# Will this change to a Trainium2 kernel pass its check?

The kernel runs 3 model parts in a row (pythia410, gru, glmedge) on the 8 cores of one Trainium2 chip. It is written with Tile and Bass and kept as a source tree under src/, which a build step joins into one file. The check builds it, runs it in the instruction-level simulator with the race detector on, and compares the outputs with a reference. The source before the change passes.

## The change

~~~diff
--- a/src/glmedge/attend.py
+++ b/src/glmedge/attend.py
@@ -8,7 +8,7 @@
     pr = dve.mark(dve.eng.tensor_tensor(m.pr[:], m.qT[:], m.kn[:].unsqueeze(2).to_broadcast([P, B, G]), op=ALU.mult))
     bank = ring.take(pe)
     s = bank.f32(2, BG)
-    pe.wait(m.qT_in, *m.kT_ins)
+    pe.wait(m.qT_in, *m.kT_in)
     for b in range(B):
         for j in range(2):
             ins = pe.eng.matmul(s[:, j, G * b:G * b + G], m.kT[:, b, j, :], m.qT[:, b, :], start=True, stop=True)
--- a/src/glmedge/plan.py
+++ b/src/glmedge/plan.py
@@ -19,6 +19,6 @@
     t["wq"] = arena.place("e_wq", (P, KT, 512), BF16, arena.at("p_land"), (4, 9))
     t["wo"] = arena.place("e_wo", (P, KT, 256), BF16, arena.at("p_wup"), (5, 9))
     m = SimpleNamespace(**t)
-    m.kc_in, m.kc_free, m.y2_sent = {}, [None] * 2, ()
+    m.kc_in, m.kc_free, m.kT_in, m.y2_sent = {}, [None] * 2, [], ()
     return m, end
 
--- a/src/glmedge/prepare.py
+++ b/src/glmedge/prepare.py
@@ -34,8 +34,7 @@
     m.kc_free[q % 2] = a = pe.mark(ins)
     lane.wait(a)
     dst = m.kT[:, 4 * q:4 * q + 4].rearrange("p b j s -> p (b j) s")
-    m.kT_in = lane.mark((lane.eng.copy if q % 2 else lane.eng.tensor_copy)(dst, out))
-    m.kT_ins = getattr(m, "kT_ins", []) + [m.kT_in]
-    bank.free = (m.kT_in,)
+    m.kT_in.append(lane.mark((lane.eng.copy if q % 2 else lane.eng.tensor_copy)(dst, out)))
+    bank.free = (m.kT_in[-1],)
     yield 0.5
 
--- a/src/gru/mlp.py
+++ b/src/gru/mlp.py
@@ -60,7 +60,7 @@
     pe.wait(m.hg_in, m.wdn_in)
     hg = m.hg[:, m.hg_turn]
     a = pe.mark(chain(pe, bank.f32(n), [(m.wdn[:, i, :], hg[:, i // 2, i % 2, 0:n]) for i in range(2 * KT)]))
-    dve.wait(a, m.yg_sent, *getattr(m, "y1b_read", ()))
+    dve.wait(a, m.yg_sent, *m.y1b_read)
     y = dve.mark(dve.eng.scalar_tensor_tensor(m.y1b[:, 0:n], bank.f32(n), v.f32("g_b_mdown"), m.x1[:, s0 * B:s1 * B], op0=ALU.add, op1=ALU.add))
     bank.free = (y,)
     if s0 == 0:
--- a/src/gru/plan.py
+++ b/src/gru/plan.py
@@ -14,6 +14,6 @@
     m = SimpleNamespace(**t)
     m.bank_free, m.sent, m.state_in, m.th_free, m.h_in = [None] * 2, [None] * 2, None, None, {}
     m.x1b_sent = m.hid_sent = m.yg_sent = None
-    m.rows_sent, m.turn, m.hg_turn = (), 0, 0
+    m.rows_sent, m.y1b_read, m.turn, m.hg_turn = (), (), 0, 0
     return m, end
 
--- a/src/main.py
+++ b/src/main.py
@@ -6,7 +6,7 @@
 from src.common.banks import Ring, all_banks
 from src.common.exchange import Channel, hello
 from src.common.lanes import Lanes
-from src.common.names import BF16, F32, P
+from src.common.names import BF16, P
 from src.common.point import ToFirst
 from src.common.sections import close, lengths, touched
 from src.common.stream import Stream
@@ -23,7 +23,7 @@
     return p_config.spec() | g_config.spec() | e_config.spec()
 def tile_stack_pythia410_gru_glmedge_kernel(tc, ins, outs):
     nc = tc.nc
-    w = SimpleNamespace(pid=nc.partition_id())
+    w = SimpleNamespace(pid=nc.partition_id(), L=None)
     w.pi, w.gi, w.ei = ({n.removeprefix(c): a for n, a in ins.items() if n.startswith(c)} for c in (p_config.N, g_config.N, e_config.N))
     w.rows_of = {}
     w.y0d = [block(nc, w, 0, outs[0][256 * c:256 * c + 256, :]) for c in range(5)]
@@ -58,7 +58,7 @@
     while more:
         done, before = {}, lengths(tc.nc)
         with tc.tile_critical(done=done):
-            if not hasattr(w, "L"):
+            if w.L is None:
                 start(tc, w)
             rows = next(parts)
             more = not any(d is w.y2d for d in rows)
@@ -75,7 +75,6 @@
             done[fin, 5] = touched(tc.nc, before, tensors)
             done[rows_in, 2] = touched(tc.nc, before, (*w.y0d, *w.y1d, w.y2d))
         with tc.If(w.pid == 0):
-            for k, d in enumerate(rows):
-                queue, longest = (tc.nc.sync, 512) if more else ((tc.nc.sync, tc.nc.scalar)[k % 2], 4096)
-                queue.dma_start(out=w.rows_of[d.name], in_=d[:, :], max_dma_last_dim=longest)
+            for d in rows:
+                tc.nc.sync.dma_start(out=w.rows_of[d.name], in_=d[:, :], max_dma_last_dim=512 if more else 4096)
 
--- a/src/pythia410/loads.py
+++ b/src/pythia410/loads.py
@@ -4,9 +4,7 @@
     cols = (("g_a", 0, 8), ("b_a", 8, 8), ("g_m", 16, 8), ("b_m", 24, 8), ("b_up", 32, 4), ("b_o", 36, 1), ("b_down", 37, 1))
     m.vec_in = [stream.load(m.vecb[:, at:at + n], i[name].rearrange("(p k) -> p k", p=P)) for name, at, n in cols]
 def small(m, stream, i):
-    for a, k in enumerate(("b_q", "b_k", "b_v")):
-        m.brow_in = stream.load(m.brow[:, a, :], i[k].rearrange("(o p) -> o p", o=1))
-        m.brow_ins = getattr(m, "brow_ins", []) + [m.brow_in]
+    m.brow_in = [stream.load(m.brow[:, a, :], i[k].rearrange("(o p) -> o p", o=1)) for a, k in enumerate(("b_q", "b_k", "b_v"))]
     m.csr_in = [stream.load(m.csr[:, a, :], i[k].rearrange("(t p) n -> t (p n)", p=P)) for a, k in enumerate(("cos", "sin"))]
 def tokens(m, stream, i, pid, j):
     x = i["x"].rearrange("(c q) d -> c q d", q=CH)
--- a/src/pythia410/prepare.py
+++ b/src/pythia410/prepare.py
@@ -27,7 +27,7 @@
     dve.wait(*m.vec_in)
     m.vec_ready = dve.mark(dve.eng.tensor_copy(m.vec[:], m.vecb[:]))
     bank = ring.take(pe)
-    pe.wait(k.ready, *m.vec_in, *m.wqkv_in, *m.brow_ins)
+    pe.wait(k.ready, *m.vec_in, *m.wqkv_in, *m.brow_in)
     out = bank.f32(384)
     chain(pe, out, [(m.vecb[:, 8 + j:9 + j].to_broadcast([P, P]), m.wqkv[:, j, :]) for j in range(KT)], last=False)
     a = pe.mark(chain(pe, out, [(k.ones[0:1, :], m.brow[:].rearrange("o a p -> o (a p)"))], first=False))
--- a/src/pythia410/qkv.py
+++ b/src/pythia410/qkv.py
@@ -9,7 +9,7 @@
         t = 2 * c + j
         bank = ring.take(pe)
         pe.wait(m.xT_in[c], m.wqkv_ready)
-        m.wqkv_done = a = pe.mark(chain(pe, bank.f32(384), [(m.xT[c % 2][:, i, j * P:(j + 1) * P], m.wqkv[:, i, :]) for i in range(KT)]))
+        a = pe.mark(chain(pe, bank.f32(384), [(m.xT[c % 2][:, i, j * P:(j + 1) * P], m.wqkv[:, i, :]) for i in range(KT)]))
         s = bank.f32(6, 64)
         dve.wait(a, m.qb_free[j], m.bqkv_in)
         r = dve.mark(add(m.fr[:, j], s[:, 0:4, 0:16], m.bqkv[:, 0:4, 0:16], op=ALU.add))
--- a/src/pythia410/up.py
+++ b/src/pythia410/up.py
@@ -1,5 +1,5 @@
 from math import pi, sqrt
-from src.common.names import ACT, ALU, P
+from src.common.names import ACT, ALU
 from src.common.pe import chain
 from src.pythia410.config import CH, KT
 A = sqrt(2 / pi)
--- a/src/schedule.py
+++ b/src/schedule.py
@@ -50,9 +50,9 @@
     yield from spread(L, p, 0)
     for c in range(5):
         yield from qkv(L, p, k, ring, c)
-        yield from up(L, p, ring, c)
         if c < 4:
             yield from spread(L, p, c + 1)
+        yield from up(L, p, ring, c)
         for t in (2 * c, 2 * c + 1):
             yield from attend.peaks(L, p, k, ring, t)
 def backs(w):
@@ -126,9 +126,9 @@
     e_loads.out_weights(e, S, w.ei, p.xT_done[4])
     yield 0.0
 ORDER = (
-    "NLPFPLPLOP NTFFTFFFFF FFLFFFFFFB BBBBBBBFBB OBLFFFOFFB FFFBBBBBBB BBFFFBBBFB KBBBBLFBFC BFFTFBBBFB BBBBMFGFBG "
-    "KGGLGCFFFF FCFFFTKBGL BRBGKFBLBB FLBGGLBBBB BGRBBGBFRF FBBFBBRBFG BBBFFBRCGF FRRFCFFFBF GFBBRFGBGB BRBBGBFFBB "
-    "GBFBBGRBLF FFBBBBBRFB RBFBRBEGGR FECECFREFF EEFFERFFGE RFBGGFGGBC BRBRRBKBRB BBKGBREEGB E",
+    "NLPFPLPLOP NTFFTFFFFF FFLFFFFFFB BBBBBBBFBB OBLFFFOFFB FFFBBBBBBB BBFFFBBBFB KBBBTBLFBF CBFFFBBBFB BBBBMFGFBG "
+    "KGGGCTFFFF FCFFFKBGBR BGFBBBFBGG LBBBBBGRBB GBFRFFBBFB BRBFGBBLBF FBKRLCGFFR RFCFFFBFGF BBRFGBGBLB RBBGBFFBBG "
+    "BFBBLGRBLF FFBBBBBRFB RBFBRBEGGR FECECFREFF EEFFERFFGE RFBGGFGGBC BRBRRBKBRB BBKGBREEGB E",
     "RBRRBBEBBE BBBBRBBLBR BBBBEBEREC EECRR",
 )
 def parts(w):
~~~

## Review

The change touches the order string and spread/up order in src/schedule.py, along with several small renames and the output queue in src/main.py. This read of the whole upper part of src/schedule.py asks which generators spread and up belong to.

~~~text
$ cat -n src/schedule.py | sed -n '1,80p'
1	from src.common.weave import play, run
2	from src.glmedge import attend as e_attend
3	from src.glmedge import loads as e_loads
4	from src.glmedge import prepare as e_prepare
5	from src.glmedge import project as e_project
6	from src.glmedge.output import output
7	from src.gru import loads as g_loads
8	from src.gru import mlp as g_mlp
9	from src.gru import prepare as g_prepare
10	from src.gru import steps
11	from src.gru.config import GROUPS
12	from src.pythia410 import attend, loads, prepare
13	from src.pythia410.down import down
14	from src.pythia410.ln import norm, send, spread, warm
15	from src.pythia410.qkv import qkv
16	from src.pythia410.total import total
17	from src.pythia410.up import up
18	def begin(w):
19	    L, S, Q, k, p, ring = w.L, w.S, w.Q, w.k, w.p, w.ring
20	    loads.tokens(p, S, w.pi, w.pid, 0)
21	    loads.tokens(p, S, w.pi, w.pid, 1)
22	    loads.qkv_weights(p, S, w.pi)
23	    loads.vectors(p, Q, w.pi)
24	    loads.small(p, Q, w.pi)
25	    warm(L, k, ring)
26	    run(norm(L, p, k, ring, w.X, 0))
27	    send(p, w.X, 0)
28	def prepares(w):
29	    L, k, p, ring = w.L, w.k, w.p, w.ring
30	    prepare.qkv(L, p, k, ring)
31	    yield 0.0
32	    prepare.angles(L, p, k, ring)
33	    yield 0.0
34	    prepare.up(L, p, ring)
35	    yield 0.0
36	    prepare.constants(L, p, k)
37	    yield 0.0
38	def others(w):
39	    L, k, v, g, e = w.L, w.k, w.v, w.g, w.e
40	    e_prepare.tables(L, e)
41	    g_loads.vectors(v, w.S, w.gi, w.pid)
42	    e_loads.vectors(v, w.S, w.ei)
43	    e_loads.angles(e, w.S, w.ei)
44	    yield 0.0
45	    v.turn(L, w.ring.take(L.pe), k.ident, k.ready)
46	    yield from g_prepare.state(L, g, v, k, w.ring)
47	    yield from e_prepare.rotation(L, e, k)
48	def fronts(w):
49	    L, p, k, ring = w.L, w.p, w.k, w.ring
50	    yield from spread(L, p, 0)
51	    for c in range(5):
52	        yield from qkv(L, p, k, ring, c)
53	        yield from up(L, p, ring, c)
54	        if c < 4:
55	            yield from spread(L, p, c + 1)
56	        for t in (2 * c, 2 * c + 1):
57	            yield from attend.peaks(L, p, k, ring, t)
58	def backs(w):
59	    L, p, k, ring = w.L, w.p, w.k, w.ring
60	    for c in range(5):
61	        for f in (attend.shift, attend.weights, attend.mix):
62	            for t in (2 * c, 2 * c + 1):
63	                yield from f(L, p, k, ring, t)
64	        yield from attend.turn_mix(L, p, k, ring, c)
65	        yield from down(L, p, ring, w.X, c)
66	def late_sends(w):
67	    for c in range(1, 5):
68	        send(w.p, w.X, c, w.p.recv_in[c - 3] if c > 2 else w.p.land_in[0])
69	        yield 0.0
70	def close(w):
71	    for c in range(5):
72	        yield from total(w.L, w.p, w.k, w.ring, w.X, w.S, c, w.y0d)
73	def gru_steps(w):
74	    for c in range(4):
75	        yield from steps.drive(w.L, w.g, w.k, w.p.xg, w.p.xg_in, c)
76	        for s in (2 * c, 2 * c + 1):
77	            yield from steps.step(w.L, w.g, w.X, s)
78	def gru_rows(w):
79	    L, g, ring = w.L, w.g, w.ring
80	    for n, (s0, s1) in enumerate(GROUPS):
~~~

This read of the lower part of src/schedule.py asks which letter stands for which generator.

~~~text
$ cat -n src/schedule.py | sed -n '81,141p'
81	        if n != 3:
82	            yield from g_mlp.project(L, g, w.v, ring, w.X, w.p.odd, s0, s1)
83	        yield from g_mlp.norm(L, g, w.k, ring, s0, s1)
84	        yield from g_mlp.widen(L, g, ring, w.X, s0, s1)
85	        if n == 2:
86	            yield from g_mlp.project(L, g, w.v, ring, w.X, w.p.odd, *GROUPS[3])
87	        yield from g_mlp.narrow(L, g, w.v, w.k, ring, w.X, w.S, w.y1d[n], w.e.yg[:], s0, s1)
88	def glm_keys(w):
89	    for q in range(6):
90	        yield from e_prepare.keys(w.L, w.e, w.k, w.ring, q)
91	def glm(w):
92	    L, e, k, ring = w.L, w.e, w.k, w.ring
93	    yield from e_project.rms(L, e, w.v, k, ring, w.pid, w.g.yg_in)
94	    yield from e_project.project(L, e, ring)
95	    yield from e_project.rotate(L, e, k, ring)
96	    yield from e_attend.scores(L, e, k, ring)
97	    yield from e_attend.soft(L, e, k, ring)
98	    yield from e_attend.mix(L, e, ring, w.X)
99	    yield from output(L, e, k, ring, w.X, w.S, w.pid, w.y2d)
100	def later_loads(w):
101	    S, p, g, e = w.S, w.p, w.g, w.e
102	    S.lane.wait(p.xs_in[0])
103	    S.longest = 512
104	    loads.up_weights(p, S, w.pi)
105	    S.lane.wait(p.land_in[0])
106	    yield 0.0
107	    loads.down_weights(p, S, w.pi)
108	    yield 0.0
109	    g_loads.recurrent(g, S, w.gi, w.pid)
110	    yield 0.0
111	    loads.columns(p, S, w.pi, w.pid)
112	    for q in range(2):
113	        e_loads.keys(e, S, w.ei, q)
114	    yield 0.0
115	    g_loads.mlp(g, S, w.gi)
116	    yield 0.0
117	    for q in range(2, 6):
118	        e_loads.keys(e, S, w.ei, q)
119	        yield 0.0
120	    e_loads.kv_weights(e, S, w.ei)
121	    yield 0.0
122	    e_loads.values(e, S, w.ei)
123	    yield 0.0
124	    e_loads.q_weights(e, S, w.ei, p.xT_in[4], p.xT_done[3])
125	    yield 0.0
126	    e_loads.out_weights(e, S, w.ei, p.xT_done[4])
127	    yield 0.0
128	ORDER = (
129	    "NLPFPLPLOP NTFFTFFFFF FFLFFFFFFB BBBBBBBFBB OBLFFFOFFB FFFBBBBBBB BBFFFBBBFB KBBBBLFBFC BFFTFBBBFB BBBBMFGFBG "
130	    "KGGLGCFFFF FCFFFTKBGL BRBGKFBLBB FLBGGLBBBB BGRBBGBFRF FBBFBBRBFG BBBFFBRCGF FRRFCFFFBF GFBBRFGBGB BRBBGBFFBB "
131	    "GBFBBGRBLF FFBBBBBRFB RBFBRBEGGR FECECFREFF EEFFERFFGE RFBGGFGGBC BRBRRBKBRB BBKGBREEGB E",
132	    "RBRRBBEBBE BBBBRBBLBR BBBBEBEREC EECRR",
133	)
134	def parts(w):
135	    chains = dict(P=prepares(w), N=norm(w.L, w.p, w.k, w.ring, w.X, 1), F=fronts(w), B=backs(w), C=close(w), T=late_sends(w), O=others(w), G=gru_steps(w), R=gru_rows(w),
136	                  M=g_prepare.mlp(w.L, w.g, w.v, w.ring), K=glm_keys(w), E=glm(w), L=later_loads(w))
137	    begin(w)
138	    play(chains, ORDER[0])
139	    yield *w.y0d[0:4], *w.y1d[0:2]
140	    play(chains, ORDER[1])
141	    yield w.y0d[4], *w.y1d[2:5], w.y2d
~~~

Lines 48 to 71, 100 to 127 and 128 to 141 showed the letters: F fronts, B backs, T late_sends, L later_loads, K glm_keys. The change moves spread before up and moves T and L. What do norm, send and spread wait for in src/pythia410/ln.py?

~~~text
$ cat -n src/pythia410/ln.py | sed -n '1,46p'
1	from src.common.names import ALU, BF16, P
2	from src.common.pe import turn
3	from src.pythia410.config import EPS, KT, D
4	def norm(L, m, k, ring, X, j):
5	    pe, act, dve = L.pe, L.act, L.dve
6	    e, n = dve.eng, (P, 32)[j]
7	    x = m.xin[0:n, j, :]
8	    dve.wait(*m.x_in[j])
9	    e.bn_stats(m.st[0:n, j, 0, :], x[:, 0:512])
10	    a = dve.mark(e.bn_stats(m.st[0:n, j, 1, :], x[:, 512:1024]))
11	    dve.wait(a)
12	    a = dve.mark(e.bn_aggr(m.mv[0:n, j, :], m.st[0:n, j].rearrange("p a s -> p (a s)")))
13	    dve.wait(a)
14	    a = dve.mark(e.tensor_scalar(m.rs[0:n, j:j + 1], m.mv[0:n, j, 1:2], EPS, None, op0=ALU.add))
15	    dve.wait(a)
16	    a = dve.mark(e.reciprocal(m.rs[0:n, j:j + 1], m.rs[0:n, j:j + 1]))
17	    act.wait(a)
18	    a = act.mark(act.eng.sqrt(m.rs[0:n, j:j + 1], m.rs[0:n, j:j + 1]))
19	    dve.wait(a)
20	    a = dve.mark(e.tensor_scalar(m.xh[0:n, j, :], x, m.mv[0:n, j, 0:1], m.rs[0:n, j:j + 1], op0=ALU.subtract, op1=ALU.mult))
21	    yield 0.0
22	    bank = ring.take(pe)
23	    pe.wait(a, k.ready)
24	    tx = bank.bf16(BF16, KT, n)
25	    for i in range(KT):
26	        ins = turn(pe, tx[:, i, :], m.xh[0:n, j, i:D:KT], k.ident)
27	    m.xh_done[j] = b = pe.mark(ins)
28	    act.wait(b)
29	    for i, c in enumerate(range(4) if j == 0 else (4,)):
30	        m.xs_in[c] = act.mark(act.eng.copy(m.xs[:, c], tx[:, :, 32 * i:32 * i + 32]))
31	    bank.free = (m.xs_in[c],)
32	    yield 0.3
33	def warm(L, k, ring):
34	    bank = ring.take(L.pe)
35	    L.pe.wait(k.ready)
36	    for _ in range(16):
37	        ins = L.pe.eng.matmul(bank.f32(4, P), k.ident[:], k.ones[:].unsqueeze(1).to_broadcast([P, 4, P]), start=True, stop=True)
38	    bank.free = (L.pe.mark(ins),)
39	def send(m, X, c, *after):
40	    m.land_in[c], _ = X.xhat.gather(m.land[:, c % 3], m.xs[:, c], "R p k t -> S p R k t", m.xs_in[c], *after)
41	def spread(L, m, c):
42	    dve = L.dve
43	    dve.wait(m.land_in[c], m.xT_done.get(c - 2))
44	    dst = m.xT[c % 2][:].rearrange("p k (r t) -> p r k t", t=32)
45	    m.xT_in[c] = dve.mark(dve.eng.tensor_copy(dst, m.land[:, c % 3]))
46	    yield 0.0
~~~

Lines 48 to 71 of src/schedule.py showed that fronts runs qkv, up and spread per chunk, and the change puts spread before up. What does up in src/pythia410/up.py read of xT and mark or wait on?

~~~text
$ cat -n src/pythia410/up.py | sed -n '1,34p'
1	from math import pi, sqrt
2	from src.common.names import ACT, ALU, P
3	from src.common.pe import chain
4	from src.pythia410.config import CH, KT
5	A = sqrt(2 / pi)
6	def up(L, m, ring, c):
7	    pe, act, dve = L.pe, L.act, L.dve
8	    for hh in range(2):
9	        bank = ring.take(pe)
10	        s = bank.f32(2, CH)
11	        pe.wait(m.xT_in[c], m.wup_ready)
12	        for a in range(2):
13	            h = 2 * hh + a
14	            ins = chain(pe, s[:, a, :], [(m.wup[:, i, h:512:4], m.xT[c % 2][:, i, :]) for i in range(KT)])
15	            if a == 0:
16	                yield 1.0
17	        done = pe.mark(ins)
18	        m.xT_done[c] = done
19	        y, q, t = m.xb[:, hh], m.sq[:, hh], m.tn[:, hh]
20	        act.wait(done, m.xb_free[hh])
21	        for f, o in ((ACT.Identity, y), (ACT.Square, q)):
22	            for a in range(2):
23	                ins = act.eng.activation(o[:, a, :], s[:, a, :], f, bias=m.bup[:, 2 * hh + a:2 * hh + a + 1], scale=0.5)
24	        e = act.mark(ins)
25	        bank.free = (e,)
26	        dve.wait(e)
27	        x = dve.mark(dve.eng.tensor_scalar(q, q, 8 * 0.044715 * A, 2 * A, op0=ALU.mult, op1=ALU.add))
28	        dve.wait(x)
29	        x = dve.mark(dve.eng.tensor_tensor(q, q, y, op=ALU.mult))
30	        act.wait(x)
31	        x = act.mark(act.eng.activation(t, q, ACT.Tanh))
32	        dve.wait(x, m.hid_free[c % 2])
33	        m.xb_free[hh] = m.hid_in[c] = dve.mark(dve.eng.scalar_tensor_tensor(m.hid[:, c % 2, 2 * hh:2 * hh + 2, :], t, 1.0, y, op0=ALU.add, op1=ALU.mult))
34	        yield 1.0
~~~

Lines 51 to 57 of src/schedule.py showed qkv before up and spread in each chunk, and the patch drops wqkv_done in qkv. What does src/pythia410/qkv.py wait for, and what does it set?

~~~text
$ cat -n src/pythia410/qkv.py | sed -n '1,32p'
1	from src.common.names import ALU, BF16, P
2	from src.common.pe import chain, turn
3	from src.pythia410.config import KT
4	from src.pythia410.rope import rope
5	def qkv(L, m, k, ring, c):
6	    pe, act, dve = L.pe, L.act, L.dve
7	    add, ready = dve.eng.tensor_tensor, []
8	    for j in range(2):
9	        t = 2 * c + j
10	        bank = ring.take(pe)
11	        pe.wait(m.xT_in[c], m.wqkv_ready)
12	        m.wqkv_done = a = pe.mark(chain(pe, bank.f32(384), [(m.xT[c % 2][:, i, j * P:(j + 1) * P], m.wqkv[:, i, :]) for i in range(KT)]))
13	        s = bank.f32(6, 64)
14	        dve.wait(a, m.qb_free[j], m.bqkv_in)
15	        r = dve.mark(add(m.fr[:, j], s[:, 0:4, 0:16], m.bqkv[:, 0:4, 0:16], op=ALU.add))
16	        q = dve.mark(add(m.qb[:, j, :, 16:64], s[:, 0:4, 16:64], m.bqkv[:, 0:4, 16:64], op=ALU.add))
17	        m.v_in[t] = dve.mark(add(m.va[:, t, :, 0:64], s[:, 4:6, :], m.bqkv[:, 4:6, :], op=ALU.add))
18	        bank.free = (m.v_in[t],)
19	        ready.append((q, rope(L.pool, m, t, j, r)))
20	        yield 1.5
21	    for j in range(2):
22	        t = 2 * c + j
23	        bank = ring.take(pe)
24	        pe.wait(*ready[j])
25	        tq = bank.bf16(BF16, 4, P)
26	        for i in range(4):
27	            ins = turn(pe, tq[0:64, i, :], m.qb[:, j, i, :], k.ident)
28	        m.qb_free[j] = b = pe.mark(ins)
29	        act.wait(b)
30	        m.qk_in[t] = act.mark(act.eng.copy(m.qk[0:64, :, t * P:(t + 1) * P], tq[0:64]))
31	        bank.free = (m.qk_in[t],)
32	        yield 0.25
~~~

The order string in src/schedule.py is handed to play at lines 138 and 140. How does play in src/common/weave.py consume the string, and does it refuse a generator left unfinished or played too often?

~~~text
$ cat -n src/common/weave.py | sed -n '1,7p'
1	def run(*stages):
2	    for s in stages:
3	        for _ in s:
4	            pass
5	def play(chains, order):
6	    for letter in order.replace(" ", ""):
7	        next(chains[letter], None)
~~~

Lines 6 and 7 of weave.py showed that play takes one step for each letter, and finished chains are skipped by the None default. Line 43 of ln.py showed spread waiting on xT_done of c - 2, and lines 124 and 126 of schedule.py read xT_in and xT_done entries when L is played. Lines 100 to 127 of schedule.py showed which loads each L step issues. Which tiles do the functions of src/glmedge/loads.py fill, and which waits stand before each?

~~~text
$ cat -n src/glmedge/loads.py | sed -n '1,19p'
1	from src.common.names import P
2	def vectors(v, stream, i):
3	    v.load(stream, "e_g_a", i["g_a"][:])
4	def angles(m, stream, i):
5	    m.cs_in = [stream.load(m.csb[r:64:2, a:a + 1], i[k].rearrange("o n -> n o"), m.cs_clear)
6	               for a, k in enumerate(("cos", "sin")) for r in range(2)]
7	def keys(m, stream, i, q):
8	    src = i["k_past"].rearrange("b o (s j) e -> s (b o) j e", s=P)[:, 4 * q:4 * q + 4]
9	    m.kc_in[q] = stream.load(m.kc[:, q % 2], src, m.kc_free[q % 2])
10	def values(m, stream, i):
11	    src = i["v_past"].rearrange("b o (s j) e -> s (b o) j e", s=P)
12	    m.vc_in = [stream.load(m.vc[:, 12 * a:12 * a + 12], src[:, 12 * a:12 * a + 12]) for a in range(2)]
13	def kv_weights(m, stream, i):
14	    m.wkv_in = [stream.load(m.wkv[:, :, a * P:(a + 1) * P], i[k].rearrange("(k p) c -> p k c", p=P)) for a, k in enumerate(("w_k", "w_v"))]
15	def q_weights(m, stream, i, *free):
16	    src = i["w_q"].rearrange("(k p) c -> p k c", p=P)
17	    m.wq_in = [stream.load(m.wq[:, 8 * a:8 * a + 8, :], src[:, 8 * a:8 * a + 8, :], *free, longest=1024) for a in range(2)]
18	def out_weights(m, stream, i, *free):
19	    m.wo_in = stream.load(m.wo[:], i["w_o"].rearrange("(k p) c -> p k c", p=P), *free)
~~~

The number of yields in each stage decides where the letters fall. How many yields does each stage of src/pythia410/attend.py have, and what does it wait on?

~~~text
$ cat -n src/pythia410/attend.py | sed -n '1,80p'
1	from src.common.names import ACT, ALU, AX, BF16, P
2	from src.common.pe import turn
3	from src.pythia410.config import SCALE
4	def peaks(L, m, k, ring, t):
5	    pe, dve, j, ts = L.pe, L.dve, t % 2, slice(t * P, (t + 1) * P)
6	    nk = (t + 1) * P
7	    n_c = -(-nk // 512)
8	    for h in range(2):
9	        for c in range(n_c):
10	            n = min(512, nk - c * 512)
11	            bank = ring.take(pe)
12	            s = bank.f32(n)
13	            pe.wait(m.qk_in[t])
14	            ins = pe.eng.matmul(s, m.qk[0:64, h, ts], m.qk[0:64, 2 + h, c * 512:c * 512 + n], start=True, stop=(c < n_c - 1))
15	            if c == n_c - 1:
16	                ins = pe.eng.matmul(s[:, n - P:n], k.ident[:], k.mask[:, 0, :], start=False, stop=True)
17	            a = pe.mark(ins)
18	            dve.wait(a, m.nm_free[j])
19	            if n_c == 1:
20	                b = dve.mark(dve.eng.tensor_reduce(m.nm[:, j, h:h + 1], s, axis=AX.X, op=ALU.max, negate=True))
21	            else:
22	                b = dve.mark(dve.eng.tensor_reduce(m.mx[:, j, h, c:c + 1], s, axis=AX.X, op=ALU.max))
23	            bank.free = (b,)
24	            if n_c > 1 and c == n_c - 1:
25	                dve.wait(b)
26	                b = dve.mark(dve.eng.tensor_reduce(m.nm[:, j, h:h + 1], m.mx[:, j, h, 0:n_c], axis=AX.X, op=ALU.max, negate=True))
27	            m.nm_in[t] = b
28	            yield 0.03 + n * 0.0005
29	def shift(L, m, k, ring, t):
30	    pe, act, j, ts = L.pe, L.act, t % 2, slice(t * P, (t + 1) * P)
31	    bank = ring.take(pe)
32	    pe.wait(m.nm_in[t])
33	    out = bank.bf16(BF16, P)[64:66, :]
34	    m.nm_free[j] = a = pe.mark(turn(pe, out, m.nm[:, j, :], k.ident))
35	    act.wait(a)
36	    m.nm_in[t] = act.mark(act.eng.copy(m.qk[64:66, 0:2, ts], out.unsqueeze(1).to_broadcast([2, 2, P])))
37	    bank.free = (m.nm_in[t],)
38	    yield 0.07
39	def weights(L, m, k, ring, t):
40	    pe, act, ts = L.pe, L.act, slice(t * P, (t + 1) * P)
41	    for h in range(2):
42	        slot = 2 * (t % 2) + h
43	        for j0 in range(0, t + 1, 4):
44	            jn = min(4, t + 1 - j0)
45	            bank = ring.take(pe)
46	            s = bank.f32(jn, P)
47	            pe.wait(m.nm_in[t], m.ones_in)
48	            for j in range(j0, j0 + jn):
49	                ins = pe.eng.matmul(s[:, j - j0, :], m.qk[0:66, 2 + h, j * P:(j + 1) * P], m.qk[0:66, h, ts], start=True, stop=(j != t))
50	                if j == t:
51	                    ins = pe.eng.matmul(s[:, j - j0, :], k.ident[:], k.mask[:, 1, :], start=False, stop=True)
52	            a = pe.mark(ins)
53	            act.wait(a, m.pT_free[slot], m.xh_done[0], m.xh_done[1])
54	            m.pT_in[slot] = act.mark(act.eng.activation(m.pT[:, slot, j0:j0 + jn, :], s, ACT.Exp, scale=SCALE))
55	            bank.free = (m.pT_in[slot],)
56	            yield 0.06 * jn
57	def mix(L, m, k, ring, t):
58	    pe, dve, r = L.pe, L.dve, t % 2
59	    bank = ring.take(pe)
60	    o = bank.f32(2, 65)
61	    for h in range(2):
62	        slot = 2 * r + h
63	        pe.wait(m.pT_in[slot], m.v_in[t], m.ones_in)
64	        for j in range(t + 1):
65	            ins = pe.eng.matmul(o[:, h, :], m.pT[:, slot, j, :], m.va[:, j, h, :], start=(j == 0), stop=(j == t))
66	        m.pT_free[slot] = a = pe.mark(ins)
67	        if h == 0:
68	            yield 0.055 * (t + 1)
69	    dve.wait(a)
70	    b = dve.mark(dve.eng.reciprocal(m.rc[:, r, :], o[:, :, 64]))
71	    dve.wait(b, m.mix_free[r])
72	    b = dve.mark(dve.eng.tensor_tensor(m.mix[:, r], o[:, :, 0:64], m.rc[:, r, :].unsqueeze(2).to_broadcast([P, 2, 64]), op=ALU.mult))
73	    bank.free = (b,)
74	    m.mix_in[t] = b
75	    yield 0.055 * (t + 1)
76	def turn_mix(L, m, k, ring, c):
77	    pe, dve = L.pe, L.dve
78	    bank = ring.take(pe)
79	    out = bank.bf16(BF16, 2, P)
80	    for j in range(2):
~~~

Lines 61 to 75 of attend.py showed mix yielding between its two halves, and up.py yields likewise. The hazards are nm and hid overwritten if fronts run ahead, and xT_done read after half of up. How many yields does src/pythia410/down.py have, and what do its part and recv accesses wait for?

~~~text
$ cat -n src/pythia410/down.py | sed -n '1,22p'
1	from src.common.names import CORES, P
2	from src.common.pe import chain
3	from src.pythia410.config import CH
4	def down(L, m, ring, X, c):
5	    pe, act, r = L.pe, L.act, c % 2
6	    for dd in range(CORES // 2):
7	        bank = ring.take(pe)
8	        s = bank.f32(2, CH)
9	        pe.wait(m.mixT_in[c], m.hid_in[c], *m.wdn_in)
10	        for a in range(2):
11	            cols = slice((2 * dd + a) * P, (2 * dd + a + 1) * P)
12	            ins = chain(pe, s[:, a, :], [(m.wo[:, cols], m.mixT[:, r, :])] + [(m.wdn[:, i, cols], m.hid[:, r, i, :]) for i in range(4)])
13	            if a == 0:
14	                yield 0.62
15	        b = pe.mark(ins)
16	        act.wait(b, m.part_sent, m.cs_in)
17	        m.part_in[c] = act.mark(act.eng.copy(m.part[:, 2 * dd:2 * dd + 2, :], s))
18	        bank.free = (m.part_in[c],)
19	        yield 0.62
20	    m.mixT_free[r] = m.hid_free[r] = b
21	    m.recv_in[c], m.part_sent = X.part.swap(m.recv[:], m.part[:], "R p S t -> S p R t", m.part_in[c], m.xg_in.get(c - 1))
22	    yield 0.0
~~~

Line 21 of down.py showed recv_in set by a swap after part_in. How many yields does src/pythia410/total.py have, and what does it read from recv and write into xg?

~~~text
$ cat -n src/pythia410/total.py | sed -n '1,34p'
1	from src.common.names import ACT, ALU, BF16, CORES, P
2	from src.common.pe import turn
3	from src.pythia410.config import CH
4	def total(L, m, k, ring, X, S, c, y0d):
5	    pe, act, dve = L.pe, L.act, L.dve
6	    bank = ring.take(pe)
7	    s = bank.f32(CH)
8	    pe.wait(m.xc_in, m.recv_in[c])
9	    for j in range(2):
10	        pe.eng.matmul(s[:, j * P:(j + 1) * P], m.xc[:, 2 * c + j, :], k.ident[:], start=(j == 0), stop=False)
11	    for i in range(CORES):
12	        ins = pe.eng.matmul(s, k.ident[:], m.recv[:, i, :], start=False, stop=(i == CORES - 1))
13	    a = pe.mark(ins)
14	    if c < 4:
15	        dve.wait(a)
16	        o = dve.mark(dve.eng.tensor_scalar(m.odd[:, c, :], s[:, 1:CH:2], m.bout[:], None, op0=ALU.add))
17	        m.xg_in[c], m.odd_sent = X.odd.gather(m.xg[:, :, c * P:(c + 1) * P], m.odd[:, c, :], "R p t -> S p R t", o)
18	        act.wait(o)
19	    act.wait(a, m.y_read)
20	    y = act.mark(act.eng.activation(m.y0T[:], s, ACT.Identity, bias=m.bout[:]))
21	    bank.free = (y,)
22	    yield 1.1
23	    bank = ring.take(pe)
24	    pe.wait(y)
25	    out = bank.bf16(BF16, 2, P)
26	    for j in range(2):
27	        ins = turn(pe, out[:, j, :], m.y0T[:, j * P:(j + 1) * P], k.ident)
28	    m.y_read = b = pe.mark(ins)
29	    act.wait(b, *m.rows_sent)
30	    r = act.mark(act.eng.copy(m.rowsT[:], out))
31	    bank.free = (r,)
32	    dst = y0d[c].rearrange("(j p) (r c) -> p j r c", p=P, c=P)
33	    m.rows_sent = S.store(dst[:, :, 0, :], m.rowsT[:], r), X.first.send("y0", lambda rank: dst[:, :, rank, :], m.rowsT[:], r)
34	    yield 0.13
~~~

The files showed swap taking xg_in.get(c - 1), which is lost if C is late. B letters only count correctly with turn_mix known: how many yields do lines 76 to 87 of attend.py hold?

~~~text
$ cat -n src/pythia410/attend.py | sed -n '76,87p'
76	def turn_mix(L, m, k, ring, c):
77	    pe, dve = L.pe, L.dve
78	    bank = ring.take(pe)
79	    out = bank.bf16(BF16, 2, P)
80	    for j in range(2):
81	        pe.wait(m.mix_in[2 * c + j])
82	        ins = turn(pe, out[:, j, :], m.mix[:, j].rearrange("p h e -> p (h e)"), k.ident)
83	    m.mix_free = [pe.mark(ins)] * 2
84	    dve.wait(m.mix_free[0], m.mixT_free[c % 2])
85	    m.mixT_in[c] = dve.mark(dve.eng.tensor_copy(m.mixT[:, c % 2, :], out.rearrange("p j t -> p (j t)")))
86	    bank.free = (m.mixT_in[c],)
87	    yield 0.13
~~~

Line 9 of src/glmedge/loads.py showed a key load waiting on kc_free[q % 2] as it stands when L is played, so L before the matching K loses a wait. Where does src/glmedge/prepare.py set kc_free, and how many yields has keys?

~~~text
$ cat -n src/glmedge/prepare.py | sed -n '1,40p'
1	from src.common.names import ALU, BF16, P
2	from src.common.pe import turn
3	from src.glmedge.config import B, G
4	def tables(L, m):
5	    g, pool = L.pool.eng, L.pool
6	    a = [pool.mark(g.memset(m.swap[:], 0.0)), pool.mark(g.memset(m.one[:], 1.0)), pool.mark(g.memset(m.csb[:, 0:1], 1.0))]
7	    m.cs_clear = pool.mark(g.memset(m.csb[:, 1:2], 0.0))
8	    pool.wait(*a, m.cs_clear)
9	    g.affine_select(m.swap[:, :, 0], m.swap[:, :, 0], pattern=[[-2, 64]], compare_op=ALU.not_equal, fill=-1.0, base=-1, channel_multiplier=1)
10	    m.swap_in = pool.mark(g.affine_select(m.swap[:, :, 1], m.swap[:, :, 1], pattern=[[-2, 64]], compare_op=ALU.not_equal, fill=1.0, base=0, channel_multiplier=1))
11	    pool.wait(m.swap_in)
12	    pool.wait(pool.mark(g.memset(m.sel[:], 1.0)))
13	    pool.wait(pool.mark(g.affine_select(m.sel[:], m.sel[:], pattern=[[-G, B]], compare_op=ALU.is_ge, fill=0.0, base=0, channel_multiplier=1)))
14	    m.sel_in = pool.mark(g.affine_select(m.sel[:], m.sel[:], pattern=[[G, B]], compare_op=ALU.is_ge, fill=0.0, base=G - 1, channel_multiplier=-1))
15	    pool.wait(m.sel_in)
16	def rotation(L, m, k):
17	    dve = L.dve
18	    e = dve.eng
19	    dve.wait(*m.cs_in, m.swap_in, k.ready)
20	    e.tensor_copy(m.ident32[:], k.ident[:])
21	    a = dve.mark(e.tensor_copy(m.csf[:], m.csb[:]))
22	    dve.wait(a)
23	    a = dve.mark(e.tensor_scalar(m.rt[:], m.swap[:].rearrange("p i r -> p (i r)"), m.csf[:, 1:2], None, op0=ALU.mult))
24	    dve.wait(a)
25	    m.rt_in = dve.mark(e.scalar_tensor_tensor(m.rt[:], k.ident[:], m.csf[:, 0:1], m.rt[:], op0=ALU.mult, op1=ALU.add))
26	    yield 0.0
27	def keys(L, m, k, ring, q):
28	    pe, lane = L.pe, L.act if q % 2 else L.dve
29	    bank = ring.take(pe)
30	    pe.wait(m.kc_in[q], k.ready)
31	    out = bank.bf16(BF16, 8, P)
32	    for i in range(8):
33	        ins = turn(pe, out[:, i, :], m.kc[:, q % 2, i // 2, i % 2, :], k.ident)
34	    m.kc_free[q % 2] = a = pe.mark(ins)
35	    lane.wait(a)
36	    dst = m.kT[:, 4 * q:4 * q + 4].rearrange("p b j s -> p (b j) s")
37	    m.kT_in = lane.mark((lane.eng.copy if q % 2 else lane.eng.tensor_copy)(dst, out))
38	    m.kT_ins = getattr(m, "kT_ins", []) + [m.kT_in]
39	    bank.free = (m.kT_in,)
40	    yield 0.5
~~~

Does the changed kernel pass, with the letters counted against each producer?

## Verdict

1. The change moves spread(c+1) ahead of up(c), moves T, K and L letters in ORDER[0], tidies attributes, and puts the last rows on sync.
2. Spread (ln.py 43) waits for xT_done of up(c-1), whole by then; up(c) reads the other xT tile. Spread 3 and 4 are F32 and F49; sends 3 and 4 (T3, T4) come earlier, after B20 and B40 set recv_in[0] and recv_in[1].
3. wq is placed at land. L12 follows F53, the end of up(3), so xT_done[3] is the second-half mark.
4. kc_free: K1 precedes L6, K2 L7, K3 L8 and K4 L9; every load precedes its K.
5. recv: C1, C3, C5 precede B40, B64, B88, and C7 is in ORDER[0], before B116, so xg_in.get (down.py 21) finds its mark.
6. nm and hid: shift(t) precedes peaks(t+2); down(c) ends before up(c+2) writes hid (B20 before F34, B40 before F51, B64 before F67).
7. The weightiest risk, a lost wait in the new order, does not fire.

Forecast: passes.

## The check

~~~text
tile_stack_pythia410_gru_glmedge.py: 40 modules, 1322 lines
Relative error of output 0 in the simulator: 3.752e-03
Relative error of output 1 in the simulator: 5.029e-03
Relative error of output 2 in the simulator: 5.997e-03
1 passed
~~~

## What the pass rests on

The run passed on all three outputs, so the forecast held. The moved K and L letters share kc in two halves, and line 9 of src/glmedge/loads.py waits on kc_free. Which lines of src/ name kc_free, m.kc[ or kc_in, so that no second guard goes unseen?

~~~text
$ grep -rnE 'kc_free|m\.kc\[|kc_in|e_kc' src
src/glmedge/plan.py:16:                          arena.at("e_kc"), (4, 9))
src/glmedge/plan.py:22:    m.kc_in, m.kc_free, m.kT_in, m.y2_sent = {}, [None] * 2, [], ()
src/glmedge/prepare.py:30:    pe.wait(m.kc_in[q], k.ready)
src/glmedge/prepare.py:33:        ins = turn(pe, out[:, i, :], m.kc[:, q % 2, i // 2, i % 2, :], k.ident)
src/glmedge/prepare.py:34:    m.kc_free[q % 2] = a = pe.mark(ins)
src/glmedge/loads.py:9:    m.kc_in[q] = stream.load(m.kc[:, q % 2], src, m.kc_free[q % 2])
~~~

The grep over src/ listed kc_free at plan.py 22, prepare.py 34 and loads.py 9, so the load wait at loads.py 9 is the only reader. Without it, does the refill of a half of kc still come after the transposes that read it?

The change moves L letters, whose steps refill kc, and K letters, whose steps read it. The wait on kc_free[q % 2] at loads.py 9 holds load q on the sp lane until the PE transposes of keys(q - 2) have read that half of kc. In the new order load 2 is issued at L6 after K1 and load 4 at L8 after K3. Without the wait, sp likely runs ahead and refills kc[0] before or during those transposes, with no semaphore ordering the two, so the race detector should report a race on kc.

~~~diff
--- a/src/glmedge/loads.py
+++ b/src/glmedge/loads.py
@@ -6,7 +6,7 @@
                for a, k in enumerate(("cos", "sin")) for r in range(2)]
 def keys(m, stream, i, q):
     src = i["k_past"].rearrange("b o (s j) e -> s (b o) j e", s=P)[:, 4 * q:4 * q + 4]
-    m.kc_in[q] = stream.load(m.kc[:, q % 2], src, m.kc_free[q % 2])
+    m.kc_in[q] = stream.load(m.kc[:, q % 2], src)
 def values(m, stream, i):
     src = i["v_past"].rearrange("b o (s j) e -> s (b o) j e", s=P)
     m.vc_in = [stream.load(m.vc[:, 12 * a:12 * a + 12], src[:, 12 * a:12 * a + 12]) for a in range(2)]
~~~

A data race is likely: the build should succeed, and the simulator's race detector should stop the run with a RaceCondition on e_kc, likely between a key load from the sync queue and an earlier load of the same half.

~~~text
tile_stack_pythia410_gru_glmedge.py: 40 modules, 1322 lines
E   concourse.bass_interp.WorkerRaceCondition: Worker process crashed during simulation: 1 (exit code 1), 2 (exit code 1), 3 (exit code 1), 4 (exit code 1), 5 (exit code 1), 6 (exit code 1), 7 (exit code 1), 8 (exit code 1)
E   Worker 1 raised bass_rust.RaceCondition: Single-core race (core 0)
E   WRITE(timed_kernel/e_kc_182) without proper synchronization with prior op WRITE(timed_kernel/e_kc_182) that updates w2 to 48, but this WRITE only waited on w2 >= 32. Both are SDMA packets (numbered per (queue, engine) ring, over the whole run, in the order their producers registered them): prior is packets on HWDGE queue of SP (qSPDynamicHW) engines 0,1,2,3,4,5,6,7,8,9,10,11,12,13,14,15 (#34 on engine 0); current is packets on HWDGE queue of SP (qSPDynamicHW) engines 0,1,2,3,4,5,6,7,8,9,10,11,12,13,14,15 (#39 on engine 0): same ring (engine 0), but no packet from #34 up to (not including) #39 carries DMB or WB, and a bit on the later packet itself orders nothing before it. Remedy: DMB or WB on the earlier packet (or one between them) if the producer can set it, else wait the earlier DMA's semaphore before issuing the later one.
E   Prior Instruction I-635 :  SP DMACopy wait:S[w2]>=32 out=[dt.bfloat16@timed_kernel/e_kc_182_set:[[2048, 128], [256, 4], [1, 256]]] in=[dt.bfloat16@glmedge_k_past_set:[[256, 128], [32768, 4], [1, 256]]] queue=qSPDynamicHW mode=Copy oob_is_err=True cce_op=AluOpType.bypass single_packet=False ant_dge_precooked=True  update:S[w2]+=16 layer=timed_kernel
E   Current Instruction I-1060 :  SP DMACopy wait:S[w7]>=32 out=[dt.bfloat16@timed_kernel/e_kc_182_set:[[2048, 128], [256, 4], [1, 256]]] in=[dt.bfloat16@glmedge_k_past_set+262144:[[256, 128], [32768, 4], [1, 256]]] queue=qSPDynamicHW mode=Copy oob_is_err=True cce_op=AluOpType.bypass single_packet=False ant_dge_precooked=True  update:S[w7]+=16 layer=timed_kernel
E   Prior WRITE AP: PhysicalAccessPattern(ap=[[2048, 128], [256, 4], [1, 256]], offset=0, dtype=dt.bfloat16, dynamic_ap_info=None, memref='timed_kernel/e_kc_182', memsetref='timed_kernel/e_kc_182_set', shape_register=None, bass_ap=None)
E   Current WRITE AP: PhysicalAccessPattern(ap=[[2048, 128], [256, 4], [1, 256]], offset=0, dtype=dt.bfloat16, dynamic_ap_info=None, memref='timed_kernel/e_kc_182', memsetref='timed_kernel/e_kc_182_set', shape_register=None, bass_ap=None)
E   Shadow view of prior WRITE:380
E   Shadow view of current WRITE:380
E   Prior Instruction Traceback:
E     File "test_sim_stack_pythia410_gru_glmedge.py", line 1161, in test_tile_stack_pythia410_gru_glmedge
E       _rtest()
E     File "test_sim_stack_pythia410_gru_glmedge.py", line 867, in test_tile_stack_pythia410_gru_glmedge
E       _ret = tile_stack_pythia410_gru_glmedge_kernel(tc, ins, outs)
E     File "src/main.py:44, in tile_stack_pythia410_gru_glmedge_kernel
E       store(tc, w, schedule__parts(w), tensors)
E     File "src/main.py:63, in store
E       rows = next(parts)
E     File "src/schedule.py:138, in schedule__parts
E       common_weave__play(chains, schedule__ORDER[0])
E     File "src/common/weave.py:7, in common_weave__play
E       next(chains[letter], None)
E     File "src/schedule.py:113, in schedule__later_loads
E       glmedge_loads__keys(e, S, w.ei, q)
E     File "src/glmedge/loads.py:9, in glmedge_loads__keys
E       m.kc_in[q] = stream.load(m.kc[:, q % 2], src)
E     File "src/common/stream.py:11, in load
E       self.lane.eng.dma_start(out=dst, in_=src, max_dma_last_dim=longest or self.longest).then_inc(self.sems[i], 16)
E   Current Instruction Traceback:
E     File "test_sim_stack_pythia410_gru_glmedge.py", line 1161, in test_tile_stack_pythia410_gru_glmedge
E       _rtest()
E     File "test_sim_stack_pythia410_gru_glmedge.py", line 867, in test_tile_stack_pythia410_gru_glmedge
E       _ret = tile_stack_pythia410_gru_glmedge_kernel(tc, ins, outs)
E     File "src/main.py:44, in tile_stack_pythia410_gru_glmedge_kernel
E       store(tc, w, schedule__parts(w), tensors)
E     File "src/main.py:63, in store
E       rows = next(parts)
E     File "src/schedule.py:138, in schedule__parts
E       common_weave__play(chains, schedule__ORDER[0])
E     File "src/common/weave.py:7, in common_weave__play
...
E     File "src/common/stream.py:11, in load
E       self.lane.eng.dma_start(out=dst, in_=src, max_dma_last_dim=longest or self.longest).then_inc(self.sems[i], 16)
E   caused by RuntimeError: in instruction I-1060: OpDebugInfo(OpDebugInfoData { op_name: None, tensorizer_id: None, filename: Some("tile_stack_pythia410_gru_glmedge.py"), lineno: Some(170), bass_funcname: Some("common_stream__Stream.load"), kernel_name: Some("test_tile_stack_pythia410_gru_glmedge:timed_kernel"), 
E   (The other workers' errors are in this exception's `raised`, and on stderr.)
1 failed
~~~

## Why

In src/schedule.py the changed ORDER still plays each of the first four K steps before the L step that refills the same half of kc. So for key loads 2 to 5 kc_free[q % 2], set in src/glmedge/prepare.py, already holds a PE mark when src/glmedge/loads.py line 9 makes the sync lane wait on it. The transposes behind that mark follow a wait on kc_in, so it also covers the earlier load. With only that wait removed, the run stopped with a RaceCondition on e_kc between two sync-queue writes, key loads 0 and 2. No run isolated the transposes' reads, the letter order, the moved spread, the renames or the output queue. In these runs the kc refills held with the wait on the half's previous transposes, and load 2 raced with load 0 without it.

Read before the verdict: src/schedule.py:1-80, src/schedule.py:81-141, src/pythia410/ln.py:1-46, src/pythia410/up.py:1-34, src/pythia410/qkv.py:1-32, src/common/weave.py:1-7, src/glmedge/loads.py:1-19, src/pythia410/attend.py:1-80, src/pythia410/down.py:1-22, src/pythia410/total.py:1-34, src/pythia410/attend.py:76-87, src/glmedge/prepare.py:1-40.
